# Will this change to a Trainium2 kernel pass its check?

The kernel runs 3 model parts in a row (pe, gru, lumina) on the 8 cores of one Trainium2 chip. It is written with Tile and Bass and kept as a source tree under src/, which a build step joins into one file. The check builds it, runs it in the instruction-level simulator with the race detector on, and compares the outputs with a reference. The source before the change passes.

## The change

~~~diff
--- a/src/gru/section.py
+++ b/src/gru/section.py
@@ -5,7 +5,7 @@
 from src.lumina import ln
 from src.lumina import load as l_load
 from src.pe import mlp
-def section(tc, a, t, k, ins, stream, tk, every):
+def section(tc, a, t, k, ins, stream, tk):
     nc = tc.nc
     s = Sems(tc, "g", own="ho fin", pe="yt pb pt pr pz pn pe pl dn fm ht", act="r z n hl da", dve="xt dv h t1 t2 zh om on hm yp yl ye fy y st fi fo hr",
              pool="kp rs rv rp")
@@ -40,9 +40,6 @@
         out.last(nc, a, t, s)
         s.dn.wait(nc.sync, 1)
         tk |= l_load.gate_up(nc, t, ins, stream)
-        s.dn.wait(nc.sync, 2)
-        tk |= l_load.w_o(nc, t, ins, stream)
-        tk |= l_load.rows(nc, t, every, stream)
         recur.store_rest(nc, a, t, s, 0)
         for b in (1, 3, 5):
             drive.store_all(nc, a, t, s, b)
@@ -77,7 +74,7 @@
         ln.transpose(nc, a, t, k, s, t["lh1"], 2, 3)
         ln.store(nc, a, t, s, t["hn_own"][:, :, :], 2, 3)
         warm(nc, a, t, 18)
-        close(nc, a, s, done, "dve act pe pool", [(s.ho, ["hn_own"])], [every])
+        close(nc, a, s, done, "dve act pe pool", [(s.ho, ["hn_own"])])
 def down_e(nc, a, t, s, steps, n):
     for _, i in zip(range(n), steps):
         last = mlp.down_e(nc, a, t, i)
--- a/src/lumina/sections.py
+++ b/src/lumina/sections.py
@@ -1,12 +1,14 @@
 from src.common.sems import Sems, close
 from src.common.warm import warm
-from src.lumina import attention, ln, mlp, proj, qkv
-def attend(tc, a, t, k, stream, tk):
+from src.lumina import attention, ln, load, mlp, proj, qkv
+def attend(tc, a, t, k, ins, stream, tk, every):
     nc = tc.nc
     s = Sems(tc, "la", own="sd fin", pe="pj pv ms st2 po", act="q0 lr rs ex ln rc", dve="h2 on vs sq qg tt ro")
     done = {}
     a.used.clear()
     with tc.tile_critical(name="lumina_attention", done=done):
+        tk |= load.w_o(nc, t, ins, stream)
+        tk |= load.rows(nc, t, every, stream)
         for j in range(3):
             qkv.project(nc, a, t, s, j)
         for u in range(2):
@@ -37,7 +39,7 @@
         qkv.turn(nc, a, t, s, (0, 1))
         qkv.turn(nc, a, t, s, (2,))
         attention.divide(nc, a, t, s)
-        close(nc, a, s, done, "dve act pe", [(s.sd, ["lsend"])])
+        close(nc, a, s, done, "dve act pe", [(s.sd, ["lsend"])], [every])
 def project(tc, a, t, k, stream, tk):
     nc = tc.nc
     s = Sems(tc, "lo", own="ho fin", pe="pj fm ht", dve="rb m4 xt xm st fi fo hs hr", pool="rv rp")
--- a/src/schedule.py
+++ b/src/schedule.py
@@ -44,12 +44,12 @@
     y0, y1 = pe_out.buffers(nc), gru_out.buffer(nc)
     to_first(tc, pe_out.sends_g(t, y0[0]), [y0[0][:, :]], "y0")
     exchange.gather(tc, t["hn_all"][:, :, :, :], t["hn_own"][:, :, :], "R p q i -> S p R q i", hold=True,
-                    body=lambda: gru_section.section(tc, a, t, k, ins, stream, tk, every))
+                    body=lambda: gru_section.section(tc, a, t, k, ins, stream, tk))
     tc.no_sync_barrier()
     to_first(tc, pe_out.sends_e(t, y0[1]) + gru_out.sends(t, y1), [y0[1][:, :], y1[:, :]], "y1")
     flag = l_true_max.load_flag(nc, t)
     def before_heads():
-        sections.attend(tc, a, t, k, stream, tk)
+        sections.attend(tc, a, t, k, ins, stream, tk, every)
         l_true_max.again(tc, a, t, k, flag)
     exchange.scatter(tc, [(t["lrecv"][:, :, :, :], t["lsend"][:, :, :, :])], "R p n S i -> S p n R i", before_heads)
     sections.project(tc, a, t, k, stream, tk)
~~~

## Review

The diff moves load.w_o and load.rows from the gru section, behind the dn waits, into the critical section lumina_attention. This look asks where w_o, rows and every are defined and used in src/.

~~~text
$ grep -rnE '\bw_o\b|\bwo\b|\bevery\b|def rows|load\.rows|gate_up\(' src
src/pe/proj.py:11:        stream.need(nc.gpsimd, tk["w_o"][ch // 4])
src/pe/proj.py:12:        s.wo.up(nc.gpsimd.tensor_tensor(out=t["w_o"][:, ch, :], in0=t["w_o"][:, ch, :], in1=t["bc_g"][:, 0, :], op=ALU.mult))
src/pe/proj.py:26:                last = nc.tensor.matmul(a.bank(n, rows=slice(0, 96)), lhsT=t["recv_g"][:, ch, :], rhs=t["w_o"][:, ch, 512 * n : 512 * n + 512], start=ch == 0, stop=ch == 7)
src/pe/proj.py:31:                last = nc.tensor.matmul(a.bank(2, rows=slice(64 * n, 64 * n + 64)), lhsT=t["recv_e"][:, ch, :], rhs=t["w_o"][:, ch, 512 * n : 512 * n + 512], start=ch == 0, stop=ch == 7)
src/pe/front.py:20:             dve="fr vec st ag hr t1 qc ro sq nk kb cl fm rc nd", pool="ve rs wo")
src/pe/plan.py:15:    "w_o": ("C", 0, (128, 8, 1024), BF),
src/pe/mlp_section.py:7:def section(tc, a, t, k, ins, stream, tk, every):
src/pe/mlp_section.py:16:        row = stream.load(nc.sync, t["modrow"][:, :], every.rearrange("r o (c p) -> (r o c) p", p=128))
src/pe/mlp_section.py:52:        close(nc, a, s, done, "dve act pe", [(s.ge, ["hid", 2]), (s.y, ["y_g"])], [every])
src/pe/load.py:39:    w_o, w_up = (ins[n].rearrange("(c p) n -> p c n", p=128) for n in ("pe_w_o", "pe_w_up"))
src/pe/load.py:40:    k["w_o"] = [stream.load(nc.sync, t["w_o"][:, 4 * m : 4 * m + 4, :], w_o[:, 4 * m : 4 * m + 4, :]) for m in range(2)]
src/gru/drive.py:4:def rows(g):
src/gru/section.py:8:def section(tc, a, t, k, ins, stream, tk, every):
src/gru/section.py:42:        tk |= l_load.gate_up(nc, t, ins, stream)
src/gru/section.py:44:        tk |= l_load.w_o(nc, t, ins, stream)
src/gru/section.py:45:        tk |= l_load.rows(nc, t, every, stream)
src/gru/section.py:80:        close(nc, a, s, done, "dve act pe pool", [(s.ho, ["hn_own"])], [every])
src/schedule.py:40:    every = mod.gather(tc, t)
src/schedule.py:41:    mlp_section.section(tc, a, t, k, ins, stream, tk, every)
src/schedule.py:47:                    body=lambda: gru_section.section(tc, a, t, k, ins, stream, tk, every))
src/common/attend.py:8:    with nc.allow_low_precision("a maximum rounded to bfloat16 is subtracted from every key alike"):
src/lumina/attention_true_max.py:17:        with nc.allow_low_precision("a maximum rounded to bfloat16 is subtracted from every key alike"):
src/lumina/mod.py:33:    every = tc.nc.dram_tensor("mod_all", [8, 3, c.W], F32)
src/lumina/mod.py:34:    exchange.gather(tc, every[:, :, :], t["modv"][0:65:32, :], "R p f -> S R p f")
src/lumina/mod.py:35:    return every[:, :, :]
src/lumina/load.py:22:def gate_up(nc, t, ins, stream):
src/lumina/load.py:29:def w_o(nc, t, ins, stream):
src/lumina/load.py:35:def rows(nc, t, every, stream):
src/lumina/load.py:36:    k, flat = [], every.rearrange("r o f -> (r o f)")
~~~

The grep placed w_o at line 29 and rows at line 35 of src/lumina/load.py. This look asks which tiles those functions write, on which queue, and which keys they return for later waits.

~~~text
$ cat -n src/lumina/load.py | sed -n '1,50p'
1	from src.common import rope
2	from src.lumina import config as c
3	def modulation(nc, t, ins, stream):
4	    sp = nc.sync
5	    k = {"cond": stream.load(sp, t["lvrow"][:, :], ins["lumina_cond"][0, :].rearrange("(c p) -> c p", p=128))}
6	    k["b_mod"] = [stream.load(sp, t["bmod"][32 * n : 32 * n + 1, :], ins["lumina_b_mod"][c.W * n : c.W * n + c.W].partition_broadcast(1)) for n in range(3)]
7	    w = ins["lumina_w_mod"].rearrange("(c p) n -> p c n", p=128)
8	    k["w_mod"] = [stream.load(sp, t["w_mod"][:, 4 * m : 4 * m + 4, :], w[:, 4 * m : 4 * m + 4, :]) for m in range(3)]
9	    return k
10	def projections(nc, t, ins, stream):
11	    sp = nc.sync
12	    k = {"lqkv": []}
13	    for m, name in enumerate(("lumina_w_q", "lumina_w_k", "lumina_w_v")):
14	        k["lqkv"].append(stream.load(sp, t["lwraw"][:, :, 192 * m : 192 * m + 192], ins[name].rearrange("(c p) n -> p c n", p=128)))
15	    k["lg"] = [stream.load(sp, t["lgrow"][row : row + 1, 64 * j : 64 * j + 64], ins[f"lumina_g_{x}n"][:].partition_broadcast(1))
16	               for row, halves in enumerate(("qq", "kk", "qk")) for j, x in enumerate(halves)]
17	    k["lg"] += [stream.load(sp, t["lgp"][:, 64 * j : 64 * j + 64], ins[f"lumina_g_{x}n"][:].partition_broadcast(1)) for j, x in enumerate("qk")]
18	    k["lcs"] = [x for j, name in enumerate(("lumina_cos", "lumina_sin")) for x in rope.load(stream, sp, ins[name], t["lcs"], j, ((0, 2),))]
19	    return k
20	def mlp_down(nc, t, ins, stream):
21	    return {"lw_down": [stream.load(nc.sync, t["lw_down"][:, :, :], ins["lumina_w_down"].rearrange("(c p) n -> p c n", p=128))]}
22	def gate_up(nc, t, ins, stream):
23	    k = {"lw_gu": []}
24	    for m in range(2):
25	        for name, src in (("lw_gate", "lumina_w_gate"), ("lw_up", "lumina_w_up")):
26	            w = ins[src].rearrange("(c p) n -> p c n", p=128)
27	            k["lw_gu"].append(stream.load(nc.sync, t[name][:, 6 * m : 6 * m + 6, :], w[:, 6 * m : 6 * m + 6, :]))
28	    return k
29	def w_o(nc, t, ins, stream):
30	    w = ins["lumina_w_o"].rearrange("(s d) n -> d s n", d=192)
31	    k = {"lw_o": [stream.load(nc.sync, t["lw_oa"][:, 4 * m : 4 * m + 4, :], w[0:128, 4 * m : 4 * m + 4, :]) for m in range(2)]}
32	    for odd in range(2):
33	        k["lw_o"].append(stream.load(nc.sync, t["lw_ob"][64 * odd : 64 * odd + 64, :, :], w[128:192, odd::2, :]))
34	    return k
35	def rows(nc, t, every, stream):
36	    k, flat = [], every.rearrange("r o f -> (r o f)")
37	    for j in range(2, 6):
38	        for g in range(4):
39	            at = c.D * j + c.W * g
40	            k.append(stream.load(nc.sync, t[f"mod{j}"][32 * g : 32 * g + 32, :], flat[at : at + c.W].partition_broadcast(32)))
41	    return {"mod_rows": k}
~~~

w_o writes lw_oa and lw_ob, and rows writes mod2 to mod5, both on nc.sync. This look asks where those tiles, the keys lw_o and mod_rows, and the stream class appear in src/.

~~~text
$ grep -rnE 'lw_o|mod_rows|"mod[0-9]|mod\{|class Stream|Stream\(|\.need\(' src
src/pe/proj.py:9:    stream.need(nc.gpsimd, tk["bc"][0])
src/pe/proj.py:11:        stream.need(nc.gpsimd, tk["w_o"][ch // 4])
src/pe/proj.py:16:        stream.need(v, ticket)
src/pe/mlp.py:15:            stream.need(pe, ticket)
src/pe/mlp.py:27:        stream.need(nc.tensor, tk["w_down"][m // 4])
src/pe/ln_m.py:10:        stream.need(nc.tensor, ticket)
src/pe/ln_a.py:7:    stream.need(nc.vector, tk["gb"][0])
src/pe/ln_a.py:12:        stream.need(pe, ticket)
src/pe/ln_a.py:24:        stream.need(nc.scalar, ticket)
src/pe/ln_a.py:32:        stream.need(eng, ticket)
src/pe/ln_a.py:40:    stream.need(nc.vector, tk["x", i])
src/pe/load.py:31:        stream.need(nc.sync, ticket)
src/pe/load.py:37:            stream.need(nc.sync, ticket)
src/pe/qkv.py:22:        stream.need(nc.scalar, ticket)
src/gru/drive.py:22:            stream.need(pe, ticket)
src/gru/drive.py:52:        stream.need(nc.tensor, ticket)
src/gru/recur.py:10:            stream.need(pe, ticket)
src/gru/section.py:53:            stream.need(nc.vector, ticket)
src/gru/out.py:9:        stream.need(nc.tensor, ticket)
src/gru/out.py:27:        stream.need(pool, ticket)
src/schedule.py:31:    stream = Stream(tc)
src/common/stream.py:2:class Stream:
src/lumina/proj.py:9:    for ticket in tk["lw_o"]:
src/lumina/proj.py:10:        stream.need(nc.tensor, ticket)
src/lumina/proj.py:15:        w = t["lw_oa"][:, i, :] if i < 8 else t["lw_ob"][:, i - 8, :]
src/lumina/proj.py:21:    for ticket in tk["mod_rows"]:
src/lumina/proj.py:22:        stream.need(v, ticket)
src/lumina/proj.py:23:    s.m4.up(v.tensor_scalar(t["mod4"][:, :], t["mod4"][:, :], 1.0, None, ALU.add))
src/lumina/proj.py:25:    s.xt.up(v.tensor_tensor(out=t["lt32"][:, :], in0=a.bank(0, c.W), in1=t["mod2"][:, :], op=ALU.mult))
src/lumina/tables.py:4:        stream.need(nc.scalar, ticket)
src/lumina/mlp.py:9:            stream.need(nc.tensor, ticket)
src/lumina/mlp.py:27:        stream.need(nc.tensor, ticket)
src/lumina/mlp.py:47:    s.yt.up(v.tensor_tensor(out=t["lt32"][:, :], in0=a.bank(0, c.W), in1=t["mod5"][:, :], op=ALU.mult))
src/lumina/bound.py:10:        stream.need(v, ticket)
src/lumina/plan.py:30:    "lw_oa": ("A", 0, (128, 8, 1536), BF),
src/lumina/plan.py:31:    "lw_ob": ("A", 24576, (128, 4, 1536), BF),
src/lumina/plan.py:35:    "mod2": ("D", 4096, (128, 384), F32),
src/lumina/plan.py:36:    "mod3": ("D", 5632, (128, 384), F32),
src/lumina/plan.py:37:    "mod4": ("D", 7168, (128, 384), F32),
src/lumina/plan.py:38:    "mod5": ("D", 8704, (128, 384), F32),
(53 lines in all)
~~~

src/lumina/plan.py lines 30 to 38 place lw_oa and lw_ob in region A from 0 and 24576, and mod2 to mod5 in region D from 4096. This look asks which other tiles share regions A and D.

~~~text
$ grep -rnE ': \("[AD]", ' src
src/pe/plan.py:3:    "x": ("A", 0, (128, 10, 1024), BF),
src/pe/plan.py:4:    "hT": ("A", 20480, (128, 8, 1280), BF),
src/pe/plan.py:5:    "wraw": ("A", 40960, (128, 3, 8, 128), BF),
src/pe/plan.py:6:    "wqkv": ("A", 47104, (128, 3, 8, 128), BF),
src/pe/plan.py:7:    "hrow0": ("A", 53248, (128, 1024), BF),
src/pe/plan.py:8:    "hrow1": ("A", 55296, (128, 1024), BF),
src/pe/plan.py:9:    "hrow2": ("D", 30720, (128, 1024), BF),
src/pe/plan.py:10:    "qk0": ("A", 57344, (128, 2, 1280), BF),
src/pe/plan.py:11:    "csrow": ("A", 62464, (128, 2, 10, 32), BF),
src/pe/plan.py:12:    "w_down": ("A", 0, (128, 32, 1024), BF),
src/pe/plan.py:16:    "csdup": ("D", 19456, (128, 2, 10, 128), BF),
src/pe/plan.py:17:    "vec": ("D", 3136, (128, 48), F32),
src/pe/plan.py:18:    "gain": ("D", 3328, (128, 8), F32),
src/pe/plan.py:19:    "bqk": ("D", 3872, (128, 2), BF),
src/pe/plan.py:20:    "gb_a": ("D", 3424, (128, 2, 8), BF),
src/pe/plan.py:21:    "mv": ("D", 3456, (128, 16, 2), F32),
src/pe/plan.py:22:    "rs": ("D", 3584, (128, 16), F32),
src/pe/plan.py:23:    "beff": ("D", 3648, (128, 4), F32),
src/pe/plan.py:24:    "raw": ("D", 3680, (128, 2, 12), F32),
src/pe/plan.py:25:    "ksm": ("D", 3776, (128, 8), F32),
src/pe/plan.py:26:    "fm": ("D", 3808, (128, 8), F32),
src/pe/plan.py:27:    "flag": ("D", 3840, (1, 1), I32),
src/pe/plan.py:28:    "fmx": ("D", 2912, (128, 2, 3), F32),
src/pe/plan.py:29:    "cosT": ("D", 4096, (128, 1280), BF),
src/pe/plan.py:30:    "sinT": ("D", 6656, (128, 1280), BF),
src/pe/plan.py:31:    "QA": ("D", 9216, (128, 1280), BF),
src/pe/plan.py:32:    "QB": ("D", 11776, (128, 1280), BF),
src/pe/plan.py:33:    "KA": ("D", 28160, (128, 1280), BF),
src/pe/plan.py:34:    "KB": ("D", 61440, (128, 1280), BF),
src/pe/plan.py:35:    "V": ("D", 14336, (128, 10, 192), BF),
src/pe/plan.py:36:    "bvrow": ("D", 18176, (1, 128), BF),
src/pe/plan.py:37:    "bvraw": ("D", 18432, (1, 128), BF),
src/pe/plan.py:38:    "sq0": ("D", 25600, (128, 512), BF),
src/pe/plan.py:39:    "sq1": ("D", 26624, (128, 512), BF),
src/pe/plan.py:40:    "rope_tmp": ("D", 32768, (128, 2, 512), BF),
src/pe/plan.py:41:    "PT": ("D", 19456, (128, 3, 1024), BF),
src/pe/plan.py:42:    "nmx": ("D", 27648, (128, 10, 2), BF),
src/pe/plan.py:43:    "rc": ("D", 30720, (128, 2, 256), F32),
src/pe/plan.py:44:    "cl": ("D", 32768, (128, 2, 256), F32),
src/pe/plan.py:45:    "send_g": ("D", 34816, (128, 8, 96), BF),
(117 lines in all)
~~~

The earlier grep named line 31 of src/schedule.py as the place the stream is created and the diff changes lines 47 and 52. This look asks in which order sections, gathers and loads run around attend.

~~~text
$ cat -n src/schedule.py | sed -n '1,65p'
1	from src.common import exchange, order
2	from src.common.arena import Arena
3	from src.common.consts import Consts
4	from src.common.first import to_first
5	from src.common.sems import Sems
6	from src.common.stream import Stream
7	from src.gru import out as gru_out
8	from src.gru import section as gru_section
9	from src.gru.plan import PLAN as GRU_PLAN
10	from src.lumina import attention_true_max as l_true_max
11	from src.lumina import mod, sections
12	from src.lumina import out as l_out
13	from src.lumina.plan import EARLY as LUMINA_EARLY
14	from src.lumina.plan import PLAN as LUMINA_PLAN
15	from src.pe import attention_true_max, back, front, load, mlp_section
16	from src.pe import out as pe_out
17	from src.pe.plan import PLAN as PE_PLAN
18	def run(tc, ins, outs):
19	    nc = tc.nc
20	    Sems.start()
21	    a = Arena(nc)
22	    k = Consts(tc, a)
23	    t = a.place(PE_PLAN)
24	    a.place(LUMINA_EARLY)
25	    a.place(GRU_PLAN)
26	    a.place(LUMINA_PLAN)
27	    nc.vector.memset(t["ones"][:, :], 1.0)
28	    nc.vector.memset(t["V"][:, :, 64:128], 1.0)
29	    k.early(nc)
30	    k.sums(nc)
31	    stream = Stream(tc)
32	    def before_mix():
33	        tk = front.section(tc, a, t, k, ins, stream)
34	        tc.no_sync_barrier()
35	        load.own_rows(nc, t, ins, nc.gpsimd.partition_id())
36	        attention_true_max.again(tc, a, t, k)
37	        return tk
38	    tk = exchange.scatter(tc, [(t["recv_g"][:, :, :], t["send_g"][:, :, :]), (t["recv_e"][:, :, :], t["send_e"][:, :, :])], body=before_mix)
39	    back.section(tc, a, t, k, ins, stream, tk)
40	    every = mod.gather(tc, t)
41	    mlp_section.section(tc, a, t, k, ins, stream, tk, every)
42	    tc.no_sync_barrier()
43	    pid, pid_act = nc.sync.partition_id(), nc.scalar.partition_id()
44	    y0, y1 = pe_out.buffers(nc), gru_out.buffer(nc)
45	    to_first(tc, pe_out.sends_g(t, y0[0]), [y0[0][:, :]], "y0")
46	    exchange.gather(tc, t["hn_all"][:, :, :, :], t["hn_own"][:, :, :], "R p q i -> S p R q i", hold=True,
47	                    body=lambda: gru_section.section(tc, a, t, k, ins, stream, tk, every))
48	    tc.no_sync_barrier()
49	    to_first(tc, pe_out.sends_e(t, y0[1]) + gru_out.sends(t, y1), [y0[1][:, :], y1[:, :]], "y1")
50	    flag = l_true_max.load_flag(nc, t)
51	    def before_heads():
52	        sections.attend(tc, a, t, k, stream, tk)
53	        l_true_max.again(tc, a, t, k, flag)
54	    exchange.scatter(tc, [(t["lrecv"][:, :, :, :], t["lsend"][:, :, :, :])], "R p n S i -> S p n R i", before_heads)
55	    sections.project(tc, a, t, k, stream, tk)
56	    arrived = exchange.gather(tc, t["lh2_all"][:, :, :, :], t["lh2_own"][:, :, :], "R p q i -> S p R q i")
57	    for store in (*pe_out.store(nc, y0, outs[0], pid == 0), nc.sync.dma_start(out=outs[1][:, :], in_=y1[:, :], cond=pid == 0)):
58	        order.behind(tc, store, arrived, "output stores run beside lumina's MLP, not beside its exchanges")
59	    sections.feed_forward(tc, a, t, k, stream, tk)
60	    exchange.scatter(tc, [(t["lpr"][:, u, :], t[f"lps{u}"][:, :]) for u in range(2)], "R (S i) f -> S (R i) f")
61	    l_out.send(tc, t, lambda: sections.finish(tc, a, t, k))
62	    l_out.store(nc, t, outs[2], (pid == 0, pid_act == 0))
~~~

The region grep was cut at 40 of 117 lines and printed tiles of src/pe/plan.py; schedule.py lines 51 to 54 hand attend to the lumina scatter as its body, after the gru gather. This look asks which lumina tiles live in regions A and D at the offsets of lw_oa, lw_ob and mod2 to mod5.

~~~text
$ cat -n src/lumina/plan.py | sed -n '1,80p'
1	from src.common.arena import BF, F32, I32
2	EARLY = {
3	    "w_mod": ("A", 0, (128, 12, 1152), BF),
4	    "modv": ("D", 14336, (65, 384), F32),
5	    "bmod": ("D", 64512, (65, 384), BF),
6	    "lvrow": ("D", 18688, (12, 128), BF),
7	    "condb": ("D", 18944, (128, 12), BF),
8	    "lwraw": ("C", 0, (128, 12, 576), BF),
9	    "lgrow": ("C", 13824, (3, 128), BF),
10	    "lcs": ("C", 14080, (128, 2, 2, 32), BF),
11	    "lcsdup": ("C", 14336, (128, 2, 2, 128), BF),
12	    "modrow": ("C", 15360, (72, 128), F32),
13	    "cosL": ("C", 15872, (128, 256), BF),
14	    "sinL": ("D", 18944, (128, 256), BF),
15	    "modT": ("D", 15104, (128, 72), F32),
16	    "scaleT": ("D", 15392, (128, 72), F32),
17	    "modb": ("D", 15680, (128, 72), BF),
18	    "lbias": ("D", 3904, (128, 16), F32),
19	    "lgv": ("D", 3968, (128, 4), F32),
20	    "lraw": ("D", 4000, (128, 12), F32),
21	    "lmv": ("D", 4064, (128, 4), F32),
22	    "lbv": ("D", 64512, (1, 192), BF),
23	    "lgp": ("D", 64256, (1, 128), BF),
24	    "lgs": ("D", 3008, (1, 4), BF),
25	    "lsb": ("D", 2944, (128, 4), F32),
26	    "lflag": ("D", 2976, (1, 1), I32),
27	    "lwqkv": ("D", 31744, (128, 6, 576), BF),
28	}
29	PLAN = {
30	    "lw_oa": ("A", 0, (128, 8, 1536), BF),
31	    "lw_ob": ("A", 24576, (128, 4, 1536), BF),
32	    "lw_gate": ("A", 36864, (128, 12, 512), BF),
33	    "lw_up": ("A", 49152, (128, 12, 512), BF),
34	    "lw_down": ("C", 0, (128, 4, 1536), BF),
35	    "mod2": ("D", 4096, (128, 384), F32),
36	    "mod3": ("D", 5632, (128, 384), F32),
37	    "mod4": ("D", 7168, (128, 384), F32),
38	    "mod5": ("D", 8704, (128, 384), F32),
39	    "lt32": ("D", 10240, (128, 384), F32),
40	    "lxm": ("D", 11776, (128, 384), F32),
41	    "lh1": ("D", 13312, (128, 384), BF),
42	    "hn_own": ("B", 0, (128, 6, 32), BF),
43	    "hn_all": ("C", 12288, (128, 8, 6, 32), BF),
44	    "hn2": ("B", 3456, (128, 6, 256), BF),
45	    "lqg": ("B", 6528, (128, 3, 256), BF),
46	    "lsq": ("B", 8064, (128, 3, 256), BF),
47	    "lq0": ("B", 9600, (128, 3, 256), BF),
48	    "lrs": ("B", 11136, (128, 3, 256), BF),
49	    "ltmp": ("B", 12672, (128, 3, 256), BF),
50	    "lrope": ("B", 14208, (128, 3, 256), BF),
51	    "lk2": ("B", 15744, (64, 256), BF),
52	    "lV": ("B", 16256, (128, 2, 320), BF),
53	    "lP": ("B", 17536, (128, 3, 2, 256), BF),
54	    "lln": ("B", 59392, (128, 768), F32),
55	    "lnmx": ("B", 20640, (128, 4), BF),
56	    "lnmT": ("B", 20672, (128, 256), BF),
57	    "lrc": ("B", 21696, (128, 3, 256), F32),
58	    "lsend": ("B", 24768, (128, 2, 8, 32), BF),
59	    "lrecv": ("B", 25792, (128, 2, 8, 32), BF),
60	    "lrb": ("B", 26816, (128, 4, 32), BF),
61	    "lmodh": ("B", 27648, (128, 384), F32),
62	    "lh2": ("B", 29184, (128, 384), BF),
63	    "lh2_own": ("B", 29952, (128, 12, 32), BF),
64	    "lh2_all": ("B", 30720, (128, 8, 12, 32), BF),
65	    "lsg": ("B", 36864, (128, 4, 256), F32),
66	    "lhid": ("B", 40960, (128, 4, 256), BF),
67	    "lps0": ("B", 43008, (128, 1536), BF),
68	    "lps1": ("B", 46080, (128, 1536), BF),
69	    "lpr": ("B", 49152, (128, 2, 1536), BF),
70	    "lout": ("B", 55296, (128, 2, 1536), BF),
71	    "ly": ("B", 64512, (128, 384), BF),
72	}
~~~

The schedule printed the order of sections; the body of the gru section and its helpers are not shown yet. This look asks what the dn waits on lines 40 to 45 of src/gru/section.py guard, and what stands after them on nc.sync.

~~~text
$ cat -n src/gru/section.py | sed -n '1,80p'
1	from src.common.sems import Sems, close
2	from src.common.warm import warm
3	from src.gru import config as c
4	from src.gru import drive, load, out, recur
5	from src.lumina import ln
6	from src.lumina import load as l_load
7	from src.pe import mlp
8	def section(tc, a, t, k, ins, stream, tk, every):
9	    nc = tc.nc
10	    s = Sems(tc, "g", own="ho fin", pe="yt pb pt pr pz pn pe pl dn fm ht", act="r z n hl da", dve="xt dv h t1 t2 zh om on hm yp yl ye fy y st fi fo hr",
11	             pool="kp rs rv rp")
12	    done = {}
13	    a.used.clear()
14	    with tc.tile_critical(name="gru", done=done):
15	        tk["gxl"] = load.last_rows(nc, t, stream)
16	        e = iter(range(mlp.M))
17	        down_e(nc, a, t, s, e, 8)
18	        drive.first_state(nc, a, t, k, s, stream, tk)
19	        for half in range(2):
20	            drive.transpose_rows(nc, a, t, k, s, half)
21	        for b in range(6):
22	            drive.all_rows(nc, a, t, s, stream, tk, b)
23	        for gate in (0, 2, 1):
24	            drive.share(nc, a, t, s, 0, gate)
25	        for step in range(c.STEPS):
26	            for gate in (0, 2, 1):
27	                recur.state_share(nc, a, t, s, stream, tk, step, gate)
28	            if step + 1 < c.STEPS:
29	                drive.share(nc, a, t, s, step + 1, 0)
30	                warm(nc, a, t, 1)
31	                drive.share(nc, a, t, s, step + 1, 2)
32	            else:
33	                out.early(nc, a, t, s, stream, tk)
34	            recur.turn_state(nc, a, t, k, s, step, "zh")
35	            if step + 1 < c.STEPS:
36	                drive.share(nc, a, t, s, step + 1, 1)
37	                down_e(nc, a, t, s, e, 5)
38	            recur.turn_state(nc, a, t, k, s, step, "on")
39	            warm(nc, a, t, 1 if step < 4 else 0)
40	        out.last(nc, a, t, s)
41	        s.dn.wait(nc.sync, 1)
42	        tk |= l_load.gate_up(nc, t, ins, stream)
43	        s.dn.wait(nc.sync, 2)
44	        tk |= l_load.w_o(nc, t, ins, stream)
45	        tk |= l_load.rows(nc, t, every, stream)
46	        recur.store_rest(nc, a, t, s, 0)
47	        for b in (1, 3, 5):
48	            drive.store_all(nc, a, t, s, b)
49	        for step in range(c.STEPS):
50	            recur.gates(nc, a, t, s, step)
51	            recur.store_rest(nc, a, t, s, step + 1)
52	        for ticket in tk["gh0"]:
53	            stream.need(nc.vector, ticket)
54	        s.h.up(nc.vector.tensor_copy(t["gh"][:, :], t["gh0"][:, :]))
55	        recur.store_main(nc, a, t, s, 0)
56	        drive.store_rows(nc, a, t, s)
57	        for b in (0, 2, 4):
58	            drive.store_all(nc, a, t, s, b)
59	        for step in range(c.STEPS):
60	            recur.products(nc, a, t, s, step)
61	            recur.store_main(nc, a, t, s, step + 1)
62	            if step == c.STEPS - 2:
63	                s.dn.wait(nc.vector, 2)
64	                mlp.finish(nc, a, t, s, "e")
65	                s.ye.up(nc.vector.drain(fusable=True))
66	        out.add_last(nc, a, t, s)
67	        s.yl.wait(nc.vector, 1)
68	        ln.stats(nc, t, s, t["gyl"][:, :])
69	        out.add_early(nc, a, t, s)
70	        ln.mix(nc, a, t, k, s, 2)
71	        ln.unmix(nc, a, t, s, 2)
72	        for n in range(1, 6):
73	            recur.keep(nc, t, s, n)
74	        out.residuals(nc, t, s, stream, tk)
75	        ln.rstd(nc, t, k, s)
76	        ln.normalize_first(nc, t, s)
77	        ln.transpose(nc, a, t, k, s, t["lh1"], 2, 3)
78	        ln.store(nc, a, t, s, t["hn_own"][:, :, :], 2, 3)
79	        warm(nc, a, t, 18)
80	        close(nc, a, s, done, "dve act pe pool", [(s.ho, ["hn_own"])], [every])
~~~

Lines 43 to 45 of src/gru/section.py show that w_o and rows were issued after dn reached 2 on nc.sync, while plan lines 30 and 31 and w_down overlap in region A from 0. The listing ends at line 80. This look asks how src/common/sems.py sets up, waits on and closes a section's semaphores.

~~~text
$ grep -rnE '.*' src/common/sems.py
1:ENGINES = {"pe": "tensor", "act": "scalar", "dve": "vector", "pool": "gpsimd"}
2:class Sem:
3:    def __init__(self, tc, name):
4:        self.sem = tc.alloc_semaphore(name)
5:        self.n = self.base = 0
6:        self.seen = {}
7:    def rebase(self):
8:        self.base = self.n
9:        return self
10:    def count(self):
11:        return self.n - self.base
12:    def up(self, inst, by=1):
13:        inst.then_inc(self.sem, by)
14:        self.n += by
15:        return self.count()
16:    def wait(self, engine, value):
17:        key = str(engine.engine)
18:        value += self.base
19:        if value > self.base and value > self.seen.get(key, 0):
20:            engine.wait_ge(self.sem, value)
21:            self.seen[key] = value
22:class Sems:
23:    banks = {}
24:    @classmethod
25:    def start(cls):
26:        cls.banks.clear()
27:    def __init__(self, tc, section, own="", **by_engine):
28:        for name in own.split():
29:            setattr(self, name, Sem(tc, f"{section}_{name}"))
30:        for engine, names in by_engine.items():
31:            bank = self.banks.setdefault(engine, [])
32:            for i, name in enumerate(names.split()):
33:                if i == len(bank):
34:                    bank.append(Sem(tc, f"{engine}_{i}"))
35:                assert not hasattr(self, name), name
36:                setattr(self, name, bank[i].rebase())
37:def close(nc, a, s, done, engines, early=(), dram=(), most=None, late=()):
38:    named = [n for _, names in early for n in names]
39:    for sem, names in early:
40:        done[(sem.sem, sem.n)] = a.whole(*names)
(45 lines in all)
~~~

Lines 29 to 41 of src/lumina/load.py send every moved load through stream.load, and src/lumina/proj.py calls stream.need on the tickets. This look asks how a ticket is counted in src/common/stream.py, and whether a load outside the order of the old place can meet another ticket.

~~~text
$ cat -n src/common/stream.py | sed -n '1,60p'
1	DEPTH = 12
2	class Stream:
3	    def __init__(self, tc):
4	        self.tc = tc
5	        self.rings = {}
6	        self.seen = {}
7	    def load(self, queue, out, in_):
8	        key = str(queue.engine)
9	        if key not in self.rings:
10	            self.rings[key] = [0, [self.tc.alloc_semaphore(f"load_{key.split('.')[-1]}_{i}") for i in range(DEPTH)]]
11	        ring = self.rings[key]
12	        turn, sem = ring[0] // DEPTH, ring[1][ring[0] % DEPTH]
13	        if turn:
14	            queue.wait_ge(sem, 16 * turn)
15	        queue.dma_start(out=out, in_=in_).then_inc(sem, 16)
16	        ring[0] += 1
17	        return sem, 16 * (turn + 1)
18	    def need(self, engine, ticket):
19	        sem, value = ticket
20	        key = (str(engine.engine), sem.num)
21	        if value > self.seen.get(key, 0):
22	            engine.wait_ge(sem, value)
23	            self.seen[key] = value
~~~

Lines 7 to 15 and 36 of src/common/sems.py show counters that only rise, with a base per section; src/common/stream.py makes each ticket from a semaphore of the queue's ring and a count. This look asks how close fills done, what a.used covers and how exchange runs its body, all under src/common.

~~~text
$ grep -rnE 'done\[|fin\b|\bused|hold|body|collective|named|\bearly\b|drain|wait_ge\(|wait\(|def (whole|gather|scatter|to_first)|for .* in (dram|late|engines|early)' src/common
src/common/first.py:10:def to_first(tc, sends, wholes, stream):
src/common/first.py:12:    with tc.collective(replica_groups=ALL, shared_outs=wholes, sems=1, stream=stream) as cc:
src/common/norm.py:14:    sem.wait(nc.gpsimd, sem.up(first))
src/common/arena.py:10:    def __init__(self, used):
src/common/arena.py:12:        self.used = used
src/common/arena.py:14:        self.used.add(name)
src/common/arena.py:23:        self.used = set()
src/common/arena.py:24:        self.t = Tensors(self.used)
src/common/arena.py:38:        self.used.add(i // 2)
src/common/arena.py:42:    def whole(self, *names):
src/common/arena.py:49:        names = [n for n in self.used if n not in but]
src/common/stream.py:14:            queue.wait_ge(sem, 16 * turn)
src/common/stream.py:22:            engine.wait_ge(sem, value)
src/common/consts.py:31:    def early(self, nc):
src/common/exchange.py:4:def scatter(tc, pairs, pattern="R p S f -> S p R f", body=nothing):
src/common/exchange.py:5:    with tc.collective(replica_groups=ALL, shared_outs=[r for r, _ in pairs], sems=len(pairs)) as cc:
src/common/exchange.py:6:        made = body()
src/common/exchange.py:11:def gather(tc, recv, send, pattern="R p f -> S p R f", hold=False, body=nothing):
src/common/exchange.py:12:    with tc.collective(replica_groups=ALL, shared_outs=[recv], sems=1) as cc:
src/common/exchange.py:13:        body()
src/common/exchange.py:15:        return cc.wait_inc(cc.sems[0], n, acquire=[recv], block_collective=hold)
src/common/exchange.py:16:def publish(tc, sends, wholes, stream="outputs", body=nothing):
src/common/exchange.py:17:    with tc.collective(replica_groups=ALL, shared_outs=wholes, sems=1, stream=stream) as cc:
src/common/exchange.py:18:        body()
src/common/sems.py:16:    def wait(self, engine, value):
src/common/sems.py:20:            engine.wait_ge(self.sem, value)
src/common/sems.py:37:def close(nc, a, s, done, engines, early=(), dram=(), most=None, late=()):
src/common/sems.py:38:    named = [n for _, names in early for n in names]
src/common/sems.py:39:    for sem, names in early:
src/common/sems.py:40:        done[(sem.sem, sem.n)] = a.whole(*names)
src/common/sems.py:42:        done[(most.sem, most.n)] = a.touched(*named, *late)
src/common/sems.py:43:    for e in engines.split():
src/common/sems.py:44:        s.fin.up(getattr(nc, ENGINES[e]).drain(fusable=True))
src/common/sems.py:45:    done[(s.fin.sem, s.fin.n)] = (a.whole(*late) if most else a.touched(*named)) + list(dram)
~~~

src/common/sems.py lines 43 to 45 raise fin after the named engines drain and, where close gets no most, as in gru, mark the touched names not listed in early done at that count; gru names pe among them. The order for lw_oa over w_down now rests on tile_critical. This look asks how its entry wait is placed and what done must cover in lib/concourse.

~~~text
$ grep -rnE 'tile_critical|_critical_done|done_by|critical.*(wait|engine|done)|\bdone\b.*(sem|critical|wait)' lib/concourse
(library or docs, not printed)
~~~

The lib grep pointed to tile_rust.pyi line 849 for the definition of tile_critical. This look asks whether entry covers tiles that a critical section touches by DMA from nc.sync, and what done changes.

~~~text
$ cat -n lib/concourse/tile_rust.pyi | sed -n '849,918p'
(library or docs, not printed)
~~~

The stub at lib/concourse/tile_rust.pyi line 849 gave tile_critical's signature only, so it did not show the entry wait or what done changes. No line read shows which engine waits at the entry of a section with done=. The question left open is whether the entry of lumina_attention holds nc.sync until gru's fin.

## Verdict

1. Change: w_o (lw_oa, lw_ob) and rows (mod2 to mod5) are issued on nc.sync at the start of lumina_attention, without s.dn.wait(nc.sync, 2).

2. Overwrite of w_down: src/pe/plan.py line 12 puts it at A 0, 32 x 1024 x 2 = 65536 bytes. lw_oa starts at A 0 and lw_ob ends at 24576 + 12288 = 36864. Before, dn 2 on nc.sync guarded this. Now src/common/sems.py lines 43 to 45 raise fin after the PE drain, among others, and release gru's touched names other than hn_own there. w_down is likely one of them through down_e. Whether the entry makes nc.sync wait for that release was not shown. This risk weighs most and stays open, likely ordered because Tile sees lw_oa overlap w_down.

3. D 4096 to 10240: src/lumina/plan.py lists no other tile there. GRU tiles there were not read; the later position likely only lengthens their safe life. Open, small.

4. Tickets: src/common/stream.py lines 7 to 17 give each load its ring turn on nc.sync. src/lumina/proj.py lines 9, 10, 21 and 22 wait for lw_o and mod_rows, after attend in src/schedule.py lines 52 to 55. Closed for these readers.

5. Counters: those of src/common/sems.py (lines 7 to 15) only rise, with a base per section; the removed wait leaves no unmatched count. Closed.

6. every: its read moves with its entry in close. Likely no refusal and no cycle.

Weighed together: passes.

Forecast: passes.

## The check

~~~text
tile_stack_pe_gru_lumina.py: 49 modules, 2157 lines
Relative error of output 0 in the simulator: 3.133e-03
Relative error of output 1 in the simulator: 4.551e-03
Relative error of output 2 in the simulator: 4.994e-03
1 passed
~~~

## What the pass rests on

The check passed, so the order of lw_oa behind w_down's reads held; lines read so far did not show by what. This look, from the tile_critical stub, asks which docs lines say how a section's entry waits and what done changes.

~~~text
$ grep -rnE 'tile_critical|done=' docs
(library or docs, not printed)
~~~

The diff moved loads off dn 2, and line 17 of src/gru/section.py calls that file's down_e, which calls down_e of src/pe/mlp.py. This look asks where w_down is read in src/pe/mlp.py and on which engine, so that the order it needs can be named.

~~~text
$ cat -n src/pe/mlp.py | sed -n '1,60p'
1	from concourse import mybir
2	from src.pe import config as c
3	from src.pe.proj import OWN, bc
4	AF = mybir.ActivationFunctionType
5	ALU = mybir.AluOpType
6	M = c.HIDDEN // 128
7	UP_BANKS = (0, 1, 4, 5)
8	LATE = 16
9	ORDER = tuple(range(LATE, M)) + tuple(range(LATE))
10	def up(nc, a, t, s, stream, tk, m):
11	    pe = nc.tensor
12	    half, at = m // 16, 128 * (m % 16)
13	    if m % 16 == 0:
14	        for ticket in tk["w_up", half]:
15	            stream.need(pe, ticket)
16	    s.ge.wait(pe, m - 3)
17	    ps = a.bank(UP_BANKS[m % 4], 160)
18	    for ch in range(c.K):
19	        last = pe.matmul(ps, lhsT=t[f"w_up{half}"][:, ch, at : at + 128], rhs=t["h2T"][:, ch, :], start=ch == 0, stop=ch == c.K - 1)
20	    s.up.up(last)
21	def gelu(nc, a, t, s, m):
22	    s.up.wait(nc.scalar, m + 1)
23	    s.ge.up(nc.scalar.activation(t["hid"][:, m, :], a.bank(UP_BANKS[m % 4], 160), AF.Gelu_apprx_tanh, bias=t["vec"][:, 16 + m : 17 + m]))
24	def down_g(nc, a, t, s, stream, tk, n):
25	    for i, m in enumerate(ORDER):
26	        s.ge.wait(nc.tensor, m + 1)
27	        stream.need(nc.tensor, tk["w_down"][m // 4])
28	        last = nc.tensor.matmul(a.bank(2 + n, rows=slice(0, 96)), lhsT=t["hid"][:, m, 0:96], rhs=t["w_down"][:, m, 512 * n : 512 * n + 512], start=i == 0, stop=i == M - 1)
29	    s.dn.up(last)
30	def down_e(nc, a, t, i):
31	    m = ORDER[i]
32	    for n in range(2):
33	        last = nc.tensor.matmul(a.bank(6, rows=slice(64 * n, 64 * n + 64)), lhsT=t["hid"][:, m, 96:160], rhs=t["w_down"][:, m, 512 * n : 512 * n + 512], start=i == 0, stop=i == M - 1)
34	    return last
35	def finish(nc, a, t, s, own, n=0):
36	    rows, cols = slice(0, OWN[own]), slice(512 * n, 512 * n + 512)
37	    if own == "g":
38	        s.dn.wait(nc.vector, n + 1)
39	        s.xm.wait(nc.vector, 2)
40	    tmp = t["bb_" + own][:, cols]
41	    s.fy.up(nc.vector.tensor_tensor(out=tmp, in0=a.bank(2 + n if own == "g" else 6, rows=rows), in1=bc(t, own, 2)[:, cols], op=ALU.mult))
42	    s.fy.wait(nc.vector, s.fy.count())
43	    s.y.up(nc.vector.tensor_tensor(out=t["y_" + own][:, cols], in0=t["xb_" + own][:, cols], in1=tmp, op=ALU.add))
~~~

src/common/sems.py line 45 hands touched names to fin, but what counts as touched was not shown. This look asks how src/common/arena.py records a name and lays out its regions.

~~~text
$ cat -n src/common/arena.py | sed -n '1,60p'
1	from concourse import mybir
2	BF = mybir.dt.bfloat16
3	F32 = mybir.dt.float32
4	I32 = mybir.dt.int32
5	SIZE = {BF: 2, F32: 4, I32: 4}
6	REGIONS = {"A": (0, 65536), "B": (65536, 65536), "C": (131072, 16384), "D": (147456, 65344)}
7	TOTAL = 212800
8	BANK = 512
9	class Tensors(dict):
10	    def __init__(self, used):
11	        super().__init__()
12	        self.used = used
13	    def __getitem__(self, name):
14	        self.used.add(name)
15	        return super().__getitem__(name)
16	class Arena:
17	    def __init__(self, nc):
18	        self.nc = nc
19	        base = -(-nc.sbuf_base // 32) * 32
20	        self.slab = nc.alloc_sbuf_tensor("arena_slab", [128, TOTAL], mybir.dt.uint8)
21	        self.base = base
22	        self.pairs = [nc.alloc_psum_tensor(f"banks{2 * i}{2 * i + 1}", [128, 2 * BANK], F32) for i in range(4)]
23	        self.used = set()
24	        self.t = Tensors(self.used)
25	    def place(self, plan):
26	        for name, (region, offset, shape, dtype) in plan.items():
27	            start, room = REGIONS[region]
28	            size = SIZE[dtype]
29	            for n in shape[1:]:
30	                size *= n
31	            assert offset % 32 == 0 and offset + size <= room, (name, offset, size, room)
32	            assert name not in self.t, name
33	            self.t[name] = self.nc.alloc_sbuf_tensor_at(name, list(shape), dtype, offset=self.base + start + offset)
34	        return self.t
35	    def bank(self, i, cols=BANK, rows=slice(0, 128), at=0):
36	        start = BANK * (i % 2) + at
37	        assert start + cols <= 2 * BANK
38	        self.used.add(i // 2)
39	        return self.pairs[i // 2][rows, start : start + cols]
40	    def bank_bf(self, i, cols=2 * BANK, rows=slice(0, 128), at=0):
41	        return self.bank(i, cols // 2, rows, at // 2).bitcast(BF)
42	    def whole(self, *names):
43	        out = []
44	        for n in names:
45	            x = self.pairs[n] if isinstance(n, int) else dict.__getitem__(self.t, n)
46	            out.append(x[tuple(slice(None) for _ in x.shape)])
47	        return out
48	    def touched(self, *but):
49	        names = [n for n in self.used if n not in but]
50	        return self.whole(*sorted(names, key=str))
~~~

Line 17 of src/gru/section.py starts down_e, whose end lies past line 80 and was not printed. This look asks when dn rises in it and after which matmul.

~~~text
$ cat -n src/gru/section.py | sed -n '70,90p'
70	            recur.keep(nc, t, s, n)
71	        out.residuals(nc, t, s, stream, tk)
72	        ln.rstd(nc, t, k, s)
73	        ln.normalize_first(nc, t, s)
74	        ln.transpose(nc, a, t, k, s, t["lh1"], 2, 3)
75	        ln.store(nc, a, t, s, t["hn_own"][:, :, :], 2, 3)
76	        warm(nc, a, t, 18)
77	        close(nc, a, s, done, "dve act pe pool", [(s.ho, ["hn_own"])])
78	def down_e(nc, a, t, s, steps, n):
79	    for _, i in zip(range(n), steps):
80	        last = mlp.down_e(nc, a, t, i)
81	        if i in (mlp.LATE - 1, mlp.M - 1):
82	            s.dn.up(last)
~~~

Lines 30 to 34 and 80 to 82 show PE reading w_down, dn rising at steps i = LATE - 1 and i = M - 1; arena records names on lookup. The docs grep pointed to 02-tile.md lines 118 to 160 for critical sections. This look asks which engines wait at entry, and for which tiles, with done=.

~~~text
$ cat -n docs/trainium-docs/programming-models/02-tile.md | sed -n '118,164p'
(library or docs, not printed)
~~~

Lines 118 to 164 of the Tile page say that done= takes away the general wait at the entry, with exceptions listed there, and that Tile orders each instruction of the body after what came before on its own tensors; at the edges of a body, tensors that alloc_sbuf_tensor_at put on common bytes under different names are ordered as if they were one. w_down counts as touched, hence goes under fin. This try asks whether releasing w_down early breaks the kernel.

The safety rests most on close in src/gru/section.py listing w_down under fin. lw_oa and lw_ob share bytes with w_down under other names, all placed by alloc_sbuf_tensor_at, so Tile treats them as aliases of w_down and their loads in lumina_attention wait for the full count of fin, raised by the drains of dve, act, pe and pool. The patch lists w_down under a new semaphore wd, raised by the first down_e step. Nothing then holds the loads for the remaining matmuls unless an earlier instruction on nc.sync does. After dn 1 on nc.sync, the remaining steps read m 0 to 15, bytes that lw_oa (m 0 to 11) and lw_ob (from m 12) overwrite, so a data race or a bad read is likely.

~~~diff
--- a/src/gru/section.py
+++ b/src/gru/section.py
@@ -7,7 +7,7 @@
 from src.pe import mlp
 def section(tc, a, t, k, ins, stream, tk):
     nc = tc.nc
-    s = Sems(tc, "g", own="ho fin", pe="yt pb pt pr pz pn pe pl dn fm ht", act="r z n hl da", dve="xt dv h t1 t2 zh om on hm yp yl ye fy y st fi fo hr",
+    s = Sems(tc, "g", own="ho fin wd", pe="yt pb pt pr pz pn pe pl dn fm ht", act="r z n hl da", dve="xt dv h t1 t2 zh om on hm yp yl ye fy y st fi fo hr",
              pool="kp rs rv rp")
     done = {}
     a.used.clear()
@@ -74,10 +74,12 @@
         ln.transpose(nc, a, t, k, s, t["lh1"], 2, 3)
         ln.store(nc, a, t, s, t["hn_own"][:, :, :], 2, 3)
         warm(nc, a, t, 18)
-        close(nc, a, s, done, "dve act pe pool", [(s.ho, ["hn_own"])])
+        close(nc, a, s, done, "dve act pe pool", [(s.ho, ["hn_own"]), (s.wd, ["w_down"])])
 def down_e(nc, a, t, s, steps, n):
     for _, i in zip(range(n), steps):
         last = mlp.down_e(nc, a, t, i)
+        if i == 0:
+            s.wd.up(last)
         if i in (mlp.LATE - 1, mlp.M - 1):
             s.dn.up(last)
 
~~~

The build likely succeeds and the run likely fails with a RaceCondition, or with a read of w_down that finds bytes written through lw_oa. A pass would mean that nc.sync is held by something else.

~~~text
tile_stack_pe_gru_lumina.py: 49 modules, 2159 lines
E   concourse.bass_interp.WorkerRaceCondition: Worker process crashed during simulation: 1 (exit code 1), 2 (exit code 1), 3 (exit code 1), 4 (exit code 1), 5 (exit code 1), 6 (exit code 1), 7 (exit code 1), 8 (exit code 1)
E   Worker 1 raised bass_rust.RaceCondition: Single-core race (core 0)
E   WRITE(timed_kernel/lw_oa_219) without proper synchronization with prior op READ(timed_kernel/w_down_115) which is PE instruction #1257, but this WRITE is only synchronized with PE instructions through #1256. The current op is SDMA packets on HWDGE queue of SP (qSPDynamicHW) engines 0,1,2,3,4,5,6,7,8,9,10,11,12,13,14,15 (#95 on engine 0).
E   Prior Instruction I-3210 :  PE Matmult out=[dt.float32@banks67_set:[[1024, 64], [1, 512]]] in=[dt.bfloat16@timed_kernel/w_down_115_set:[[32768, 128], [1, 512]], dt.bfloat16@timed_kernel/hid_161_set+96:[[5120, 128], [1, 64]]] start_tensor_calc=False stop_tensor_calc=False tile_size=(128, 64) tile_position=(0, 0)  layer=timed_kernel
E   Current Instruction I-4508 :  SP DMACopy wait:S[g_wd]>=1 out=[dt.bfloat16@timed_kernel/lw_oa_219_set:[[12288, 128], [1536, 4], [1, 1536]]] in=[dt.bfloat16@lumina_w_o_set:[[1536, 128], [294912, 4], [1, 1536]]] queue=qSPDynamicHW mode=Copy oob_is_err=True cce_op=AluOpType.bypass single_packet=False ant_dge_precooked=True  update:S[load_SP_11]+=16 layer=timed_kernel
E   Prior READ AP: PhysicalAccessPattern(ap=[[32768, 128], [1, 512]], offset=0, dtype=dt.bfloat16, dynamic_ap_info=None, memref='timed_kernel/w_down_115', memsetref='timed_kernel/w_down_115_set', shape_register=None, bass_ap=None)
E   Current WRITE AP: PhysicalAccessPattern(ap=[[12288, 128], [1536, 4], [1, 1536]], offset=0, dtype=dt.bfloat16, dynamic_ap_info=None, memref='timed_kernel/lw_oa_219', memsetref='timed_kernel/lw_oa_219_set', shape_register=None, bass_ap=None)
E   Shadow view of prior READ:43
E   Shadow view of current WRITE:1802
E   Prior Instruction Traceback:
E     File "test_sim_stack_pe_gru_lumina.py", line 1161, in test_tile_stack_pe_gru_lumina
E       _rtest()
E     File "test_sim_stack_pe_gru_lumina.py", line 867, in test_tile_stack_pe_gru_lumina
E       _ret = tile_stack_pe_gru_lumina_kernel(tc, ins, outs)
E     File "src/main.py:8, in tile_stack_pe_gru_lumina_kernel
E       schedule__run(tc, ins, outs)
E     File "src/schedule.py:46, in schedule__run
E       common_exchange__gather(tc, t["hn_all"][:, :, :, :], t["hn_own"][:, :, :], "R p q i -> S p R q i", hold=True,
E     File "src/common/exchange.py:13, in common_exchange__gather
E       body()
E     File "src/schedule.py:47, in <lambda>
E       body=lambda: gru_section__section(tc, a, t, k, ins, stream, tk))
E     File "src/gru/section.py:37, in gru_section__section
E       gru_section__down_e(nc, a, t, s, e, 5)
E     File "src/gru/section.py:80, in gru_section__down_e
E       last = pe_mlp__down_e(nc, a, t, i)
E     File "src/pe/mlp.py:33, in pe_mlp__down_e
E       last = nc.tensor.matmul(a.bank(6, rows=slice(64 * n, 64 * n + 64)), lhsT=t["hid"][:, m, 96:160], rhs=t["w_down"][:, m, 512 * n : 512 * n + 512], start=i == 0, stop=i == pe_mlp__M - 1)
E   Current Instruction Traceback:
E     File "test_sim_stack_pe_gru_lumina.py", line 1161, in test_tile_stack_pe_gru_lumina
E       _rtest()
E     File "test_sim_stack_pe_gru_lumina.py", line 867, in test_tile_stack_pe_gru_lumina
E       _ret = tile_stack_pe_gru_lumina_kernel(tc, ins, outs)
E     File "src/main.py:8, in tile_stack_pe_gru_lumina_kernel
E       schedule__run(tc, ins, outs)
E     File "src/schedule.py:54, in schedule__run
E       common_exchange__scatter(tc, [(t["lrecv"][:, :, :, :], t["lsend"][:, :, :, :])], "R p n S i -> S p n R i", before_heads)
E     File "src/common/exchange.py:6, in common_exchange__scatter
E       made = body()
E     File "src/schedule.py:52, in before_heads
...
E     File "src/common/stream.py:15, in load
E       queue.dma_start(out=out, in_=in_).then_inc(sem, 16)
E   caused by RuntimeError: in instruction I-4508: OpDebugInfo(OpDebugInfoData { op_name: None, tensorizer_id: None, filename: Some("tile_stack_pe_gru_lumina.py"), lineno: Some(209), bass_funcname: Some("common_stream__Stream.load"), kernel_name: Some("test_tile_stack_pe_gru_lumina:timed_kernel"), 
E   (The other workers' errors are in this exception's `raised`, and on stderr.)
1 failed
~~~

## Why

As passed, close in src/gru/section.py lists w_down under fin, raised by drains of dve, act, pe and pool. src/common/arena.py places w_down and lw_oa with alloc_sbuf_tensor_at under different names, both from A 0. By 02-tile.md, at the edges of a done= body Tile orders tensors so placed on shared bytes, none a self-built SBTensorHandle, as one tensor, and later dependent code awaits the listed value. With w_down under wd, raised at the first down_e step, the lw_oa load waited for g_wd>=1 and raced with a later PE matmul reading w_down. In these kernels, the lw_oa load held behind a count reached after the last w_down matmul (dn 2 or fin), and raced when, without dn 2, w_down was listed at the first step's count.

Read before the verdict: src/lumina/load.py:1-50, src/schedule.py:1-65, src/lumina/plan.py:1-80, src/gru/section.py:1-80, src/common/stream.py:1-60, lib/concourse/tile_rust.pyi:849-918.
